# Will this change to a Trainium2 kernel pass its check?

The kernel runs 3 model parts in a row (qwen306, citri, f5) on the 8 cores of one Trainium2 chip. It is written with Tile and Bass and kept as a source tree under src/, which a build step joins into one file. The check builds it, runs it in the instruction-level simulator with the race detector on, and compares the outputs with a reference. The source before the change passes.

## The change

~~~diff
--- a/src/common/order.py
+++ b/src/common/order.py
@@ -10,7 +10,7 @@
         self.n += 1
         return Mark(self, self.n)
     def need(self, *marks):
-        for m in marks:
+        for m in (x for m in marks for x in (m if isinstance(m, list) else [m])):
             if m is not None and self.seen.get(m.lane, 0) < m.n:
                 self.engine.wait_ge(m.lane.sem, m.n)
                 self.seen[m.lane] = m.n
@@ -38,7 +38,8 @@
     def __exit__(self, *exc):
         if exc[0] is None:
             for t, mark in self.ends.values():
-                self.done.setdefault((mark.lane.sem, mark.n), []).append(t[:])
+                for m in mark if isinstance(mark, list) else [mark]:
+                    self.done.setdefault((m.lane.sem, m.n), []).append(t[:])
             for lane in (self.pe, self.act, self.dve, self.pool, self.sp, *self.dmas.values()):
                 if lane.n:
                     self.done.setdefault((lane.sem, lane.n), [])
--- a/src/common/stream.py
+++ b/src/common/stream.py
@@ -1,19 +1,31 @@
 from src.common.arena import BF16, P, RING
 from src.common.order import Section
 SEMS = 12
+PIECE = 2048
+UNDERWAY = 3
 class Item:
     def __init__(self, name, cols, parts):
         self.name, self.cols, self.parts = name, cols, parts
-        self.at = self.t = self.sem = self.mark = self.section = self.freed = None
+        self.at = self.t = self.mark = self.section = self.freed = None
+def pieces(item):
+    for view, src in item.parts:
+        out = view(item.t)
+        if len(out.shape) < 3:
+            yield out, src
+            continue
+        step = max(1, PIECE // (2 * out.shape[2]))
+        for k0 in range(0, out.shape[1], step):
+            k1 = min(k0 + step, out.shape[1])
+            yield out[:, k0:k1, :], src[:, k0:k1, :]
 class Stream:
     def __init__(self, kit):
         self.kit = kit
         self.sems = [kit.tc.alloc_semaphore(f"ring{i}") for i in range(SEMS)]
-        self.items, self.order, self.issued, self.head = {}, [], 0, 0
+        self.items, self.order, self.issued, self.head, self.sent = {}, [], 0, 0, 0
     def plan(self, loads, elsewhere={}):
         for name, cols, parts in loads:
             self.items[name] = item = Item(name, cols, parts)
-            item.at, item.sem = elsewhere.get(name), self.sems[len(self.order) % SEMS]
+            item.at = elsewhere.get(name)
             if item.at is None:
                 item.at = self.head if self.head + 2 * cols <= RING else 0
                 self.head = item.at + (2 * cols + 31) // 32 * 32
@@ -26,16 +38,20 @@
         with Section(self.kit, f"stream_{last}") as s:
             self.pump(s, last)
     def pump(self, s, last, engine=None):
+        underway = []
         while self.issued < len(self.order):
             item = self.order[self.issued]
-            self.issued += 1
+            self.issued, count = self.issued + 1, 0
             for before in self.overwritten(item):
                 assert before.freed, f"{item.name} would overwrite {before.name}, still in use"
                 if before.freed[0] is s:
                     s.sp.need(before.freed[1])
-            for view, src in item.parts:
-                item.mark = s.dma(item.sem, view(item.t), src, engine)
-            item.section = s
+            for out, src in pieces(item):
+                if engine is None:
+                    s.sp.need(*underway[: 1 - UNDERWAY][-1:])
+                underway.append(s.dma(self.sems[self.sent % SEMS], out, src, engine))
+                self.sent, count = self.sent + 1, count + 1
+            item.section, item.mark = s, underway[-min(count, UNDERWAY) :]
             s.ends_at(item.mark, item.t)
             if item.name == last:
                 return item
~~~

## Review

The diff rewrites Stream.pump so that an item is sent as one or more pieces on rotating semaphores, and item.mark becomes a list. This look reads the file before the change: how are marks, overwritten items and freed marks used around the hunk in src/common/stream.py?

~~~text
$ cat -n src/common/stream.py | sed -n '1,80p'
1	from src.common.arena import BF16, P, RING
2	from src.common.order import Section
3	SEMS = 12
4	class Item:
5	    def __init__(self, name, cols, parts):
6	        self.name, self.cols, self.parts = name, cols, parts
7	        self.at = self.t = self.sem = self.mark = self.section = self.freed = None
8	class Stream:
9	    def __init__(self, kit):
10	        self.kit = kit
11	        self.sems = [kit.tc.alloc_semaphore(f"ring{i}") for i in range(SEMS)]
12	        self.items, self.order, self.issued, self.head = {}, [], 0, 0
13	    def plan(self, loads, elsewhere={}):
14	        for name, cols, parts in loads:
15	            self.items[name] = item = Item(name, cols, parts)
16	            item.at, item.sem = elsewhere.get(name), self.sems[len(self.order) % SEMS]
17	            if item.at is None:
18	                item.at = self.head if self.head + 2 * cols <= RING else 0
19	                self.head = item.at + (2 * cols + 31) // 32 * 32
20	            item.t = self.kit.arena.at(f"w_{name}", [P, cols], BF16, item.at)
21	            self.order.append(item)
22	    def overwritten(self, item):
23	        end = item.at + 2 * item.cols
24	        return [o for o in self.order[: self.order.index(item)] if o.at < end and item.at < o.at + 2 * o.cols]
25	    def fill(self, last):
26	        with Section(self.kit, f"stream_{last}") as s:
27	            self.pump(s, last)
28	    def pump(self, s, last, engine=None):
29	        while self.issued < len(self.order):
30	            item = self.order[self.issued]
31	            self.issued += 1
32	            for before in self.overwritten(item):
33	                assert before.freed, f"{item.name} would overwrite {before.name}, still in use"
34	                if before.freed[0] is s:
35	                    s.sp.need(before.freed[1])
36	            for view, src in item.parts:
37	                item.mark = s.dma(item.sem, view(item.t), src, engine)
38	            item.section = s
39	            s.ends_at(item.mark, item.t)
40	            if item.name == last:
41	                return item
42	    def use(self, s, name):
43	        item = self.items[name]
44	        assert item.section is not None, f"{name} is not loaded yet"
45	        return item, (item.mark if item.section is s else None)
46	    def free(self, s, name, mark):
47	        self.items[name].freed = (s, mark)
48	        s.ends_at(mark, self.items[name].t)
~~~

The old pump put every part of an item on one semaphore and kept the last mark; use and free pass marks on. The new one rotates semaphores per piece and keeps up to three marks. How do Lane, Mark, need, dma and Section in src/common/order.py count, wait and end?

~~~text
$ cat -n src/common/order.py | sed -n '1,80p'
1	from typing import NamedTuple
2	class Mark(NamedTuple):
3	    lane: object
4	    n: int
5	class Lane:
6	    def __init__(self, engine, sem):
7	        self.engine, self.sem, self.n, self.seen = engine, sem, 0, {}
8	    def __call__(self, inst):
9	        inst.then_inc(self.sem, 1)
10	        self.n += 1
11	        return Mark(self, self.n)
12	    def need(self, *marks):
13	        for m in marks:
14	            if m is not None and self.seen.get(m.lane, 0) < m.n:
15	                self.engine.wait_ge(m.lane.sem, m.n)
16	                self.seen[m.lane] = m.n
17	class Section:
18	    def __init__(self, kit, name):
19	        self.kit, self.name, nc = kit, name, kit.nc
20	        self.pe = Lane(nc.tensor, kit.sems["pe"])
21	        self.act = Lane(nc.scalar, kit.sems["act"])
22	        self.dve = Lane(nc.vector, kit.sems["dve"])
23	        self.pool = Lane(nc.gpsimd, kit.sems["pool"])
24	        self.sp = Lane(nc.sync, kit.sems["sp"])
25	        self.dmas, self.ends, self.done = {}, {}, {}
26	    def __enter__(self):
27	        self.guard = self.kit.tc.tile_critical(name=self.name, done=self.done)
28	        self.guard.__enter__()
29	        return self
30	    def dma(self, sem, out, in_, engine=None):
31	        lane = self.dmas.setdefault(id(sem), Lane(None, sem))
32	        (engine or self.kit.nc.sync).dma_start(out=out, in_=in_).then_inc(sem, 16)
33	        lane.n += 16
34	        return Mark(lane, lane.n)
35	    def ends_at(self, mark, *tensors):
36	        for t in tensors:
37	            self.ends[id(t)] = (t, mark)
38	    def __exit__(self, *exc):
39	        if exc[0] is None:
40	            for t, mark in self.ends.values():
41	                self.done.setdefault((mark.lane.sem, mark.n), []).append(t[:])
42	            for lane in (self.pe, self.act, self.dve, self.pool, self.sp, *self.dmas.values()):
43	                if lane.n:
44	                    self.done.setdefault((lane.sem, lane.n), [])
45	        return self.guard.__exit__(*exc)
~~~

Lane.need waits per semaphore count; Section.dma adds 16 per transfer; __exit__ registers tensors under one mark each. Hazards: pieces sent with an engine argument skip the three-deep limit, and underway starts empty at each pump, so ring semaphores may be shared in flight. Which lines call pump, fill, use, free or plan?

~~~text
$ grep -rnE '\.pump\(|\.fill\(|\.use\(|\.free\(|\.plan\(|Stream\(|\.mark\b|\.sems\b' src
src/citri/mix.py:87:        items = [k.stream.use(s, f"cup{b}{g}") for g in range(3)]
src/citri/mix.py:112:            k.stream.free(s, f"cup{b}{j}", up[j])
src/citri/mix.py:142:        downs = [k.stream.use(s, f"cdown{b}{j}") for j in range(3)]
src/citri/mix.py:187:            k.stream.free(s, f"cdown{b}{j}", y[-1])
src/citri/gate.py:42:            k.stream.pump(s, fill)
src/citri/gate.py:47:        w, _ = k.stream.use(s, f"cse{b}")
src/citri/gate.py:77:        k.stream.free(s, f"cse{b}", last)
src/schedule.py:28:    k.stream.plan([*qplan.loads(k.ins), *blocks[0], *mod])
src/schedule.py:29:    k.stream.plan(blocks[1], cplan.PLACES)
src/schedule.py:30:    k.stream.plan(rest, fplan.PLACES)
src/schedule.py:42:    k.stream.fill("up2")
src/schedule.py:53:        k.stream.fill("cse1")
src/qwen306/start.py:11:        k.stream.pump(s, "wq")
src/qwen306/start.py:12:        k.stream.pump(s, "wv", nc.scalar)
src/qwen306/start.py:26:    k.stream.fill("wo3")
src/qwen306/mlp.py:21:            item, loaded = k.stream.use(s, f"{w}{j}")
src/qwen306/mlp.py:47:            k.stream.pump(s, fill)
src/qwen306/mlp.py:53:    item = [k.stream.use(s, f"down{j}") for j in range(GROUPS)]
src/qwen306/attention.py:54:            k.stream.pump(s, fill)
src/qwen306/late.py:21:        item, loaded = k.stream.use(s, f"{name}{g}")
src/qwen306/late.py:25:        m = self.mark(s, (name, g), s.pe(m))
src/qwen306/late.py:26:        k.stream.free(s, f"{name}{g}", m)
src/qwen306/late.py:34:        m = self.mark(s, ("silu", g), s.dve(nc.vector.scalar_tensor_tensor(out=sil[:], in0=sil[:], scalar=1.0, in1=self.four(bank), op0=ALU.add, op1=ALU.mult)))
src/qwen306/late.py:45:        items = [k.stream.use(s, f"down{j}")[0].t for j in range(HT // 4)]
src/qwen306/late.py:49:        m = self.mark(s, ("down", half), s.pe(m))
src/qwen306/late.py:51:            k.stream.free(s, f"down{j}", m)
src/qwen306/qkv.py:15:        self.w, self.scaled = {n: k.stream.use(s, f"w{n}")[0].t for n, _, _ in QKV}, {}
src/qwen306/qkv.py:153:            self.k.stream.free(s, f"w{name}", self.pe_q[7])
src/qwen306/oproj.py:23:    need = [k.stream.use(s, f"wo{j}") for j in range(4)]
src/qwen306/oproj.py:45:        k.stream.free(s, f"wo{j}", heads)
src/common/kit.py:11:        self.sems = {n: tc.alloc_semaphore(f"lane_{n}") for n in LANES}
src/common/kit.py:15:        self.stream = Stream(self)
src/common/stream.py:7:        self.at = self.t = self.sem = self.mark = self.section = self.freed = None
src/common/stream.py:11:        self.sems = [kit.tc.alloc_semaphore(f"ring{i}") for i in range(SEMS)]
src/common/stream.py:16:            item.at, item.sem = elsewhere.get(name), self.sems[len(self.order) % SEMS]
src/common/stream.py:27:            self.pump(s, last)
src/common/stream.py:37:                item.mark = s.dma(item.sem, view(item.t), src, engine)
src/common/stream.py:39:            s.ends_at(item.mark, item.t)
src/common/stream.py:45:        return item, (item.mark if item.section is s else None)
src/common/order.py:20:        self.pe = Lane(nc.tensor, kit.sems["pe"])
(69 lines in all)
~~~

The listing prints 40 of its 69 lines and no caller under src/f5. In one section, src/qwen306/start.py lines 11 and 12 pump up to wq, then up to wv with nc.scalar; the new code does not throttle the second pump, and it keeps at most three marks per item. What else does that section do, and which loads and waits stand around it?

~~~text
$ cat -n src/qwen306/start.py | sed -n '1,50p'
1	from src.common.order import Section
2	from src.f5.setup import load as f5_load
3	def start(k):
4	    nc, ins, q, c = k.nc, k.ins, k.q, k.consts
5	    x = ins["qwen306_x"]
6	    load_x = lambda s, i: s.dma(k.loads[i], q[f"xin{i}"][:], x[128 * i : 128 * (i + 1), :])
7	    with Section(k, "qwen_start") as s:
8	        c.build(s)
9	        ga = s.dma(k.loads[9], q["ga16"][:], ins["qwen306_g_a"].rearrange("(p k) -> p k", k=8), nc.scalar)
10	        xin = [load_x(s, 0)]
11	        k.stream.pump(s, "wq")
12	        k.stream.pump(s, "wv", nc.scalar)
13	        c.load_rows(s, k.loads[8], {n: ins[f"qwen306_{n}"] for n in ("g_qn", "g_kn", "g_m")}, 0, nc.scalar)
14	        nc.scalar.preload_act_table_set("natural_log_exp_and_others")
15	        xin += [load_x(s, i) for i in range(1, 4)]
16	        load = lambda sem, out, src: s.dma(k.loads[sem], out, src.rearrange("(i p) f -> p i f", p=128))
17	        cs, sn = load(10, q["cos"][:], ins["qwen306_cos"]), load(11, q["sin"][:], ins["qwen306_sin"])
18	        xin += [load_x(s, i) for i in range(4, 8)]
19	        for i in range(8):
20	            s.ends_at(xin[i], q[f"xin{i}"])
21	        s.ends_at(cs, q["cos"])
22	        s.ends_at(sn, q["sin"])
23	        s.dve.need(ga)
24	        m = s.dve(nc.vector.tensor_copy(q["ga"][:], q["ga16"][:]))
25	        s.ends_at(m, q["ga"], q["ga16"])
26	    k.stream.fill("wo3")
27	def vectors(k):
28	    ins, c = k.ins, k.consts
29	    with Section(k, "vectors") as s:
30	        vec = lambda b, names: {f"{n}{b}": ins[f"citri_{n}{b}"] for n in names}
31	        c.load_rows(s, k.loads[0], {n: v for b in (0, 1) for n, v in vec(b, ("taps", "g_a", "b_a", "b_down", "b_ex", "ls")).items()}, 1)
32	        f5 = {f"f5_{n}": ins[f"f5_{n}"] for n in ("cond", "b_mod", "b_q", "b_k", "b_v", "b_o", "b_up", "b_down")}
33	        f5_load(k, s)
34	        c.load_rows(s, k.loads[1], {**vec(0, ("b_up", "b_sq")), **vec(1, ("b_up", "b_sq")), **f5}, 2)
~~~

The count of pieces per item depends on the part views and their column counts. This look follows the names loads and PLACES from the plan lines in src/schedule.py: where are the load lists built, with which views and column counts?

~~~text
$ grep -rnE 'def loads|PLACES|lambda t|RING\b|QKV\b|rearrange|^def |HT =|GROUPS =' src/qwen306
src/qwen306/config.py:5:HT = HID // 128
src/qwen306/config.py:6:GROUPS = HID // 512
src/qwen306/output.py:3:def rows(k, lo, hi):
src/qwen306/output.py:5:def store(k, half):
src/qwen306/output.py:11:                nc.sync.dma_start(out=out[384:896, c0:c1].rearrange("(r t) d -> t r d", t=64), in_=y[0:64])
src/qwen306/output.py:14:                    nc.sync.dma_start(out=out[128 * tile : 128 * tile + 128, c0:c1].rearrange("(r t) d -> t r d", t=16), in_=y[64 + 16 * j : 80 + 16 * j])
src/qwen306/start.py:3:def start(k):
src/qwen306/start.py:9:        ga = s.dma(k.loads[9], q["ga16"][:], ins["qwen306_g_a"].rearrange("(p k) -> p k", k=8), nc.scalar)
src/qwen306/start.py:16:        load = lambda sem, out, src: s.dma(k.loads[sem], out, src.rearrange("(i p) f -> p i f", p=128))
src/qwen306/start.py:27:def vectors(k):
src/qwen306/mlp.py:11:def flat(ap):
src/qwen306/mlp.py:12:    return ap.rearrange("p k n -> p (k n)")
src/qwen306/mlp.py:13:def gate_up(k, s, h, hid, ready, second, extra=iter(()), late=None, fill=None):
src/qwen306/mlp.py:16:    four = lambda ap: ap.rearrange("p (k n) -> p k n", k=4)
src/qwen306/mlp.py:52:def down(k, s, hid, ready, groups, each):
src/qwen306/mlp.py:67:def own_pass(k):
src/qwen306/mlp.py:85:def partner_pass(k, x):
src/qwen306/mlp.py:100:def finish(k):
src/qwen306/mlp.py:114:            acc = ar.bank(bank)[:, 0 : EARLY * (c1 - c0)].rearrange("p (k n) -> p k n", n=EARLY)
src/qwen306/plan.py:3:QKV = (("q", 0, 256), ("k", 256, 128), ("v", 384, 128))
src/qwen306/plan.py:55:IN_RING = {f"y0all{i}": (at, [P, 8, c1 - c0], BF16) for i, (at, (c0, c1)) in enumerate(zip((40960, 47104, 53248), PIECES))}
src/qwen306/plan.py:56:def loads(ins):
src/qwen306/plan.py:58:        return lambda t: t[:].rearrange("p (k n) -> p k n", k=k)
src/qwen306/plan.py:60:        return w.rearrange("(k p) n -> p k n", p=P)
src/qwen306/plan.py:61:    out = [(f"w{w}", 8 * n, [(cut(8), ins[f"qwen306_w_{w}"].rearrange("(p k) n -> p k n", k=8))]) for w, _, n in QKV]
src/qwen306/attention.py:9:def place_of(q, i):
src/qwen306/attention.py:28:        return self.s.act(self.k.nc.scalar.copy(dst, acc.rearrange("p (h s t) -> p s h t", h=2, s=ns)))
src/qwen306/attention.py:41:            self.a = a = Attention(k, s, [i + 1 for i in ORDER], q, self.scores, self.collect, self.room, lambda u: u < 2 * EARLY or 7 in x.ev_r, lambda t: t in (LAST, LAST + 1), lambda kt: (x.ev_q[kt], x.ones), lambda: (a.exp[2 * EARLY - 1],))
src/qwen306/late.py:40:        m = s.dve(self.k.nc.vector.scalar_tensor_tensor(out=hid[:, 4 * g : 4 * g + 4, :].rearrange("p k n -> p (k n)"), in0=self.sil(g)[:], scalar=0.5, in1=self.four(bank), op0=ALU.mult, op1=ALU.mult))
src/qwen306/late.py:55:        acc = self.four(bank).rearrange("p (k n) -> p k n", k=4)
src/qwen306/late.py:62:def rows(k, s, lo, hi, bank, ready=None):
src/qwen306/late.py:75:def finish(k):
src/qwen306/qkv.py:5:from src.qwen306.plan import QKV
src/qwen306/qkv.py:14:        self.ssh = st[:, 32:56].rearrange("p (i h) -> p i h", h=3)
src/qwen306/qkv.py:15:        self.w, self.scaled = {n: k.stream.use(s, f"w{n}")[0].t for n, _, _ in QKV}, {}
src/qwen306/qkv.py:16:        self.ws = {n: k.q[f"ws{n}"] for n, _, _ in QKV}
src/qwen306/qkv.py:52:            self.ev_t[i] = s.dve(nc.vector.tensor_tensor(out=out, in0=bank.rearrange("p (k n) -> p k n", k=KT), in1=q["ga"][:].unsqueeze(2).to_broadcast([128, KT, 128]), op=ALU.mult))
src/qwen306/qkv.py:54:            self.ev_t[i] = s.dve(nc.vector.tensor_copy(out.rearrange("p k n -> p (k n)"), bank))
src/qwen306/qkv.py:74:        for name, _, n in QKV:
src/qwen306/qkv.py:102:        for name, at, n in QKV:
(48 lines in all)
~~~

In start.py the nc.scalar pump carries wk and wv; with 128 columns (plan.py line 61) the step is 2048 // 256 = 8, so one piece each, and wq makes two. Hazards open: pieces per pump, semaphore reuse across pumps and sections. What order, and which fill names, does src/schedule.py give?

~~~text
$ cat -n src/schedule.py | sed -n '1,75p'
1	from src.citri import output as citri_output
2	from src.citri import halo
3	from src.citri import plan as cplan
4	from src.citri.gate import gate
5	from src.citri.mix import block, sums
6	from src.common.arena import KEEP
7	from src.common.exchange import exchange
8	from src.common.kit import ACT, DVE, SP
9	from src.f5 import attention as f5_attention
10	from src.f5 import mlp as f5_mlp
11	from src.f5 import output as f5_output
12	from src.f5 import plan as fplan
13	from src.f5 import setup
14	from src.f5.config import PARTS
15	from src.qwen306 import late
16	from src.qwen306 import mlp as qmlp
17	from src.qwen306 import output as qwen_output
18	from src.qwen306 import plan as qplan
19	from src.qwen306.attention import Woven
20	from src.qwen306.oproj import own_x
21	from src.qwen306.start import start, vectors
22	def plans(k):
23	    plan = k.arena.plan
24	    k.q = plan(qplan.TABLE, "q") | plan(qplan.IN_RING, "q", 0)
25	    k.t = plan(cplan.TABLE, "c") | plan(cplan.IN_RING, "c", 0)
26	    k.f = plan(fplan.TABLE, "f") | plan(fplan.KEPT, "f", KEEP)
27	    blocks, (mod, rest) = cplan.loads(k.ins), fplan.loads(k.ins)
28	    k.stream.plan([*qplan.loads(k.ins), *blocks[0], *mod])
29	    k.stream.plan(blocks[1], cplan.PLACES)
30	    k.stream.plan(rest, fplan.PLACES)
31	    k.late = late.Late(k)
32	def run(k):
33	    plans(k)
34	    qwen(k)
35	    citri(k)
36	    f5(k)
37	def qwen(k):
38	    q = k.q
39	    start(k)
40	    k.rank(SP, ACT)
41	    own_x(k)
42	    k.stream.fill("up2")
43	    vectors(k)
44	    with exchange(k, q["mixRB"][:], q["mixRA"][:], sems=2) as x:
45	        Woven(k).run("cup01")
46	        for sem, half in enumerate("BA"):
47	            x.all_to_all([tuple(q[f"mix{side}{half}"][:].rearrange("p r h t -> p r (h t)") for side in "RS")], "R p S f -> S p R f", sem=sem)
48	    k.rank(DVE)
49	    qmlp.own_pass(k)
50	    with exchange(k, q["partR0"][:], q["partR1"][:], k.t["eA"][:], sems=3) as x:
51	        qmlp.partner_pass(k, x)
52	        qmlp.finish(k)
53	        k.stream.fill("cse1")
54	        halo.gather(k, x, 2)
55	def citri(k):
56	    t, f = k.t, k.f
57	    mod = (f["mod"][:].rearrange("p (r f) -> p r f", r=8), f["modS"][:], "R p f -> S p R f")
58	    with exchange(k, t["parts"][:], mod[0], sems=2) as x:
59	        block(k, 0)
60	        sums(k, x)
61	        x.all_gather(mod, sem=1)
62	    gate(k, 0, "fwo1")
63	    entry = [(f["hA"][:].rearrange("p r k t -> p r (k t)"), f["hS"][:].rearrange("p k t -> p (k t)"), "R p f -> S p R f"), (f["rsA"][:], f["rsS"][:], "R p f -> S p R f")]
64	    with exchange(k, t["parts"][:], *(out for out, _, _ in entry), sems=3) as x:
65	        block(k, 1)
66	        sums(k, x)
67	        gate(k, 1, None, lambda s: setup.prepare(k, s), lambda s, i, ready: setup.mean(k, s, i, ready))
68	        f5_attention.centre(k)
69	        x.gather_each(entry[0], sem=1)
70	        f5_attention.norm(k, lambda s: citri_output.own_rows(k, s), "fup3")
71	        x.gather_each(entry[1], sem=2, wait=True)
72	def f5(k):
73	    f, q, rows = k.f, k.q, (qwen_output.rows(k, 0, 64), citri_output.rows(k))
74	    with exchange(k, f["mA"][:], q["partRL"][:], *(out[:, 1:] for move in rows for out, _ in move), sems=5) as x:
75	        x.to_partner((q["partRL"][:], q["partSL"][:]), sem=4)
~~~

Schedule.py lines 39-42 and 53 put stream.fill sections between compute sections, and each Section starts its lane counts at 0 (order.py lines 7, 20-25 and 31). The ring semaphores now rotate per piece, so reuse across sections matters: where does the library define tile_critical, its done table and semaphore clearing?

~~~text
$ grep -rnE 'tile_critical|\bdone\b|sem_clear|clear_sem|def alloc_semaphore|_critical' lib/concourse
(library or docs, not printed)
~~~

The library grep pointed to lib/concourse/tile_rust.pyi, lines 734 and 849-854, the stubs of alloc_semaphore and tile_critical; the latter takes a done table from (semaphore, count) to lists of APs. This look asks what the pages in docs say about done, counts and when a section's semaphores restart.

~~~text
$ grep -rnE 'done=|alloc_semaphore|`done`' docs
(library or docs, not printed)
~~~

The docs grep pointed to lines 135-173 of docs/trainium-docs/programming-models/02-tile.md: counts are relative to a section's entry, and where several keys list one tile, it counts as finished only after every one of their values. What must hold of increments on a semaphore that two sections share, and for order between values in one section?

~~~text
$ cat -n docs/trainium-docs/programming-models/02-tile.md | sed -n '134,176p'
(library or docs, not printed)
~~~

Page 02-tile.md says that with done= an increment of a listed semaphore waits for the full count of the section before (line 157), that increments from other cores do not (line 174), and that the kernel has to list true values and keep other code off the semaphore (line 168). Reuse across sections by this core's own loads is therefore covered by Tile if those conditions hold. Item.mark from Stream.use is now a list: who consumes it, and which other pumps exist, f5 included?

~~~text
$ grep -rnE 'stream\.use|\.pump\(|stream\.fill|\bloaded\b|\bdowns\b|\bitems\[|\bitem\[|in need\b|\*need\b|need\[' src
src/citri/mix.py:87:        items = [k.stream.use(s, f"cup{b}{g}") for g in range(3)]
src/citri/mix.py:89:            s.pe.need(items[g][1])
src/citri/mix.py:91:                pairs = [(cols(blocks(items[g][0].t, CT)[:, kk, :], i), t["h"][:, kk, 0 : n + 1]) for kk in range(k0, k1)]
src/citri/mix.py:142:        downs = [k.stream.use(s, f"cdown{b}{j}") for j in range(3)]
src/citri/mix.py:143:        w = lambda kk, i: cols(blocks(downs[kk // 4][0].t, 4)[:, kk % 4, :], i)
src/citri/mix.py:150:            s.pe.need(gelu[g], downs[g][1])
src/citri/gate.py:42:            k.stream.pump(s, fill)
src/citri/gate.py:47:        w, _ = k.stream.use(s, f"cse{b}")
src/schedule.py:42:    k.stream.fill("up2")
src/schedule.py:53:        k.stream.fill("cse1")
src/qwen306/start.py:11:        k.stream.pump(s, "wq")
src/qwen306/start.py:12:        k.stream.pump(s, "wv", nc.scalar)
src/qwen306/start.py:26:    k.stream.fill("wo3")
src/qwen306/mlp.py:21:            item, loaded = k.stream.use(s, f"{w}{j}")
src/qwen306/mlp.py:22:            s.pe.need(loaded, *([read[j - 2], prod[j - 2]] if j > 1 else []))
src/qwen306/mlp.py:47:            k.stream.pump(s, fill)
src/qwen306/mlp.py:53:    item = [k.stream.use(s, f"down{j}") for j in range(GROUPS)]
src/qwen306/mlp.py:55:        pairs = [(cols(blocks(item[kk // 4][0].t, 4)[:, kk % 4, :], m8), hid[:, kk, :]) for kk in range(k0, k1)]
src/qwen306/mlp.py:98:        s.ends_at(last, q["hidP"], *(k.stream.items[f"down{j}"].t for j in range(GROUPS)))
src/qwen306/mlp.py:126:        s.ends_at(last, q["hidO"], *(k.stream.items[f"down{j}"].t for j in range(GROUPS)))
src/qwen306/attention.py:54:            k.stream.pump(s, fill)
src/qwen306/late.py:21:        item, loaded = k.stream.use(s, f"{name}{g}")
src/qwen306/late.py:22:        s.pe.need(loaded)
src/qwen306/late.py:45:        items = [k.stream.use(s, f"down{j}")[0].t for j in range(HT // 4)]
src/qwen306/late.py:47:            pairs = [(cols(blocks(items[kk // 4], 4)[:, kk % 4, :], 4 * half + i), hid[:, kk, :]) for kk in range(HT)]
src/qwen306/qkv.py:15:        self.w, self.scaled = {n: k.stream.use(s, f"w{n}")[0].t for n, _, _ in QKV}, {}
src/qwen306/oproj.py:23:    need = [k.stream.use(s, f"wo{j}") for j in range(4)]
src/qwen306/oproj.py:30:                pairs = [(cols(blocks(need[kk // 4][0].t, 4)[:, kk % 4, :], m8), q[name][:, kk // 2, kk % 2, :]) for kk in range(OT)]
src/qwen306/oproj.py:31:                m = chain(s, cols(bank, m8 - lo, 64), pairs, [need[kk // 4][1] for kk in range(OT)])
src/common/stream.py:15:            self.items[name] = item = Item(name, cols, parts)
src/common/stream.py:27:            self.pump(s, last)
src/common/stream.py:43:        item = self.items[name]
src/common/stream.py:44:        assert item.section is not None, f"{name} is not loaded yet"
src/common/stream.py:47:        self.items[name].freed = (s, mark)
src/common/stream.py:48:        s.ends_at(mark, self.items[name].t)
src/build.py:83:        """scopes: the local names of the enclosing functions; top: whether n runs when the module is loaded."""
src/build.py:175:    def needs(a, b, seen):  # whether loading a needs b loaded first
src/f5/mlp.py:23:    wo = [k.stream.use(s, f"fwo{j}") for j in range(2)]
src/f5/mlp.py:35:                k.stream.pump(s, "fdown3")
src/f5/mlp.py:67:    items = [k.stream.use(s, f"fup{g}") for g in range(4)]
(54 lines in all)
~~~

The uses shown pass item.mark as one argument to need (mix.py 89 and 150, mlp.py 22, late.py 22), which flattens one level; oproj.py line 31 hands a list to chain. Two hazards stay open: how chain takes its list, and whether every part view matches its source in shape. Which lines define these?

~~~text
$ grep -rnE 'cut\(|def chain|in needs|needs\[|\[1\] for|lambda t: t|return w\.|return \w+\.rearrange|def loads' src
src/citri/plan.py:42:def loads(ins):
src/citri/plan.py:43:    def cut(k):
src/citri/plan.py:44:        return lambda t: t[:, 0:3072].rearrange("p (k n) -> p k n", k=k)
src/citri/plan.py:46:        return w.rearrange("(k p) n -> p k n", p=P)
src/citri/plan.py:49:            yield f"cup{b}{j}", 3072, [(cut(6), rows(ins[f"citri_w_up{b}"][:, 512 * j : 512 * (j + 1)]))]
src/citri/plan.py:51:            yield f"cdown{b}{j}", 3072, [(cut(4), rows(ins[f"citri_w_down{b}"][512 * j : 512 * (j + 1), :]))]
src/citri/plan.py:53:            (lambda t: t[:, 0:576].rearrange("p (k n) -> p k n", k=6), rows(ins[f"citri_w_sq{b}"])),
src/citri/plan.py:54:            (lambda t: t[0:96, 576:1344], ins[f"citri_w_ex{b}"][:, :]),
src/qwen306/mlp.py:12:    return ap.rearrange("p k n -> p (k n)")
src/qwen306/plan.py:56:def loads(ins):
src/qwen306/plan.py:57:    def cut(k):
src/qwen306/plan.py:58:        return lambda t: t[:].rearrange("p (k n) -> p k n", k=k)
src/qwen306/plan.py:60:        return w.rearrange("(k p) n -> p k n", p=P)
src/qwen306/plan.py:61:    out = [(f"w{w}", 8 * n, [(cut(8), ins[f"qwen306_w_{w}"].rearrange("(p k) n -> p k n", k=8))]) for w, _, n in QKV]
src/qwen306/plan.py:63:        out.append((f"wo{j}", 4096, [(cut(4), rows(ins["qwen306_w_o"][512 * j : 512 * (j + 1), :]))]))
src/qwen306/plan.py:66:            out.append((f"{w}{j}", 4096, [(cut(8), rows(ins[f"qwen306_w_{w}"][:, 512 * j : 512 * (j + 1)]))]))
src/qwen306/plan.py:68:        out.append((f"down{j}", 4096, [(cut(4), rows(ins["qwen306_w_down"][512 * j : 512 * (j + 1), :]))]))
src/qwen306/attention.py:41:            self.a = a = Attention(k, s, [i + 1 for i in ORDER], q, self.scores, self.collect, self.room, lambda u: u < 2 * EARLY or 7 in x.ev_r, lambda t: t in (LAST, LAST + 1), lambda kt: (x.ev_q[kt], x.ones), lambda: (a.exp[2 * EARLY - 1],))
src/qwen306/qkv.py:137:            nc.vector.tensor_tensor(out=cut(t1, 0, 128), in0=cut(qk, 0, 128), in1=wide(a, 0, 128), op=ALU.mult)
src/qwen306/qkv.py:138:            nc.vector.tensor_tensor(out=cut(t2, 0, 64), in0=cut(qk, 64, 128), in1=wide(b, 0, 64), op=ALU.mult)
src/qwen306/qkv.py:139:            m = s.dve(nc.vector.tensor_tensor(out=cut(t2, 64, 128), in0=cut(qk, 0, 64), in1=wide(b, 64, 128), op=ALU.mult))
src/qwen306/oproj.py:31:                m = chain(s, cols(bank, m8 - lo, 64), pairs, [need[kk // 4][1] for kk in range(OT)])
src/common/mm.py:1:def chain(s, acc, pairs, ready=None, first=True, more=False):
src/f5/plan.py:56:def loads(ins):
src/f5/plan.py:57:    def cut(k, a=0, b=None):
src/f5/plan.py:58:        return lambda t: t[:].rearrange("p (k n) -> p k n", k=k)[:, :, a:b]
src/f5/plan.py:60:        return w.rearrange("(k p) n -> p k n", p=P)
src/f5/plan.py:61:    mod = [(f"fmod{j}", 3072, [(cut(4), rows(ins["f5_w_mod"][512 * j : 512 * (j + 1), :]))]) for j in range(2)]
src/f5/plan.py:62:    qkv = ("fqkv", 3072, [(cut(8, 128 * j, 128 * (j + 1)), rows(ins[f"f5_w_{n}"])) for j, n in enumerate("qkv")])
src/f5/plan.py:63:    wo = [(f"fwo{j}", 4096, [(cut(4), rows(ins["f5_w_o"][512 * j : 512 * (j + 1), :]))]) for j in range(2)]
src/f5/plan.py:64:    up = [(f"fup{j}", 4096, [(cut(8), rows(ins["f5_w_up"][:, 512 * j : 512 * (j + 1)]))]) for j in range(4)]
src/f5/plan.py:65:    down = [(f"fdown{j}", 4096, [(cut(4), rows(ins["f5_w_down"][512 * j : 512 * (j + 1), :]))]) for j in range(4)]
~~~

The plan files pair three-dimensional views with three-dimensional sources, except for the second part at citri/plan.py line 54, which is two-dimensional on both sides and is sent whole; chain is defined in mm.py line 1, its body still unread. src/build.py joins the files, so new names could clash: are pieces, PIECE or UNDERWAY used elsewhere, how does the build treat names, and how does chain pass ready to need?

~~~text
$ grep -rnE '\b(pieces|PIECE|UNDERWAY|underway)\b|need\(.*ready|in ready|ready\[|clash|collid|renam|SystemExit' src
src/citri/gate.py:26:        s.pe.need(ready)
src/citri/gate.py:67:            s.dve.need(ready)
src/citri/halo.py:37:    s.dve.need(ready)
src/qwen306/mlp.py:56:        return chain(s, cols(k.arena.bank(bank), m8 - c0, EARLY), pairs, [ready[kk // 4] for kk in range(k0, k1)], first=not k0, more=k1 < HT)
src/qwen306/mlp.py:57:    early = HT - 4 if ready[-1] else 0
src/qwen306/late.py:64:    s.pe.need(ready)
src/common/mm.py:4:            s.pe.need(ready[i])
src/common/norm.py:6:        s.pe.need(ready[i * len(ready) // len(tiles)] if ready else None)
src/common/norm.py:13:        s.pe.need(ready[i])
src/common/norm.py:30:    s.pe.need(ready)
src/common/consts.py:47:        s.pe.need(*ready)
src/common/attend.py:13:        self.s.pe.need(*ready)
src/common/softmax.py:10:    s.dve.need(*ready)
src/f5/setup.py:39:    s.pe.need(ready)
src/f5/setup.py:89:    s.pe.need(ready)
src/f5/attention.py:67:    s.sp.need(ready[0])
src/f5/attention.py:70:    k.stream.free(s, "fqkv", ready[2])
src/f5/attention.py:71:    s.ends_at(ready[2], f["hA"])
src/f5/attention.py:72:    bias(0, ready[0], 1.0)
src/f5/attention.py:73:    bias(1, ready[1], SCALE)
src/f5/attention.py:76:    read = bias(2, ready[2], 1.0)
src/f5/attention.py:127:        s.pe.need(self.exp[i], ready, self.out.get(i - 2))
~~~

The names pieces, PIECE and UNDERWAY appear nowhere in src/ before the change, and chain passes one entry of ready to need (mm.py line 4), so a list of marks is flattened. No clash shows. Chains' other lines and the surroundings of the pumps in gate, attention and both mlp files stay unread.

## Verdict

1. The change sends each load in one or more pieces, rotates the 12 ring semaphores per piece, lets SP wait for the piece three back where no engine is passed, and keeps at most three marks per item. Formerly one semaphore and its last count guarded an item.
2. Unlisted early piece: wo has 4 pieces (1024 columns, step 1). Before piece 4 goes out, SP has waited for piece 1; the marks cover pieces 2 to 4. Where several keys list one tile, Tile takes it as finished only after every one of their values (02-tile.md line 147). Closed.
3. The nc.scalar pump is not throttled, but start.py line 12 sends wk and wv there: 128 columns, step 8, one piece each, so no mark is lost. Closed.
4. Shared semaphore: within a pump, piece k+12 follows SP's wait for piece k+9, hence k. The start section sends 2+1+1 = 4 pieces, below 12. Across sections with done=, this core's increments of a listed semaphore wait for the full count of the section before (lines 157 and 174). Closed, if the unread pumps run once per section, which is likely.
5. Mark lists: need receives them singly (mix.py 89 and 150, mlp.py 22, late.py 22, mm.py 4). Views and sources match in the printed plan lines.
6. Overwrites keep their freed waits before an item's first piece; bytes are unmoved.
7. Deadlock weighs most: SP now stalls inside the pumps. It waits for transfers it has already issued, so a cycle is unlikely; the surroundings of gate.py 42, attention.py 54 and f5/mlp.py 35 were not read, so this stays open.

Forecast: passes.

## The check

~~~text
tile_stack_qwen306_citri_f5.py: 34 modules, 2119 lines
Relative error of output 0 in the simulator: 3.097e-03
Relative error of output 1 in the simulator: 3.607e-03
Relative error of output 2 in the simulator: 4.467e-03
1 passed
~~~

## What the pass rests on

The check passed, so no hazard of the trace fires in this run. The wait for the piece three back carries semaphore reuse and perhaps the short mark list. Which race would be reported first without that wait; where do the docs describe the semaphore-race rule?

~~~text
$ grep -rnE 'SemaphoreRace|semaphore race|race detector' docs
(library or docs, not printed)
~~~

The docs lines matched by the grep, SKILL.md 145 among them, do not show the rule for semaphore races, nor which race would come first. This look asks where lib defines the semaphore race error and what condition its text states.

~~~text
$ grep -rnE 'SemaphoreRace|semaphore race|RaceCondition' lib/concourse
(library or docs, not printed)
~~~

The lib grep pointed to race_detector.pyi lines 41-42, where SemaphoreRace is a kind of RaceCondition; the detector's condition did not show, so which race comes first stays unknown. This patch removes the wait on the piece three back and nothing else: does the kernel then race, and on a semaphore or on memory?

The need call in Stream.pump holds SP until the piece three back has landed. That wait makes piece k land before piece k+12 raises the same ring semaphore. Without it, stream_wo3 sends 4 tiles of 4 pieces, 16 on 12 semaphores, so a wait for 16 on a reused semaphore could be met by either of two pieces, and piece 1 of each tile has no mark of its own in the list.

~~~diff
--- a/src/common/stream.py
+++ b/src/common/stream.py
@@ -47,8 +47,6 @@
                 if before.freed[0] is s:
                     s.sp.need(before.freed[1])
             for out, src in pieces(item):
-                if engine is None:
-                    s.sp.need(*underway[: 1 - UNDERWAY][-1:])
                 underway.append(s.dma(self.sems[self.sent % SEMS], out, src, engine))
                 self.sent, count = self.sent + 1, count + 1
             item.section, item.mark = s, underway[-min(count, UNDERWAY) :]
~~~

The build should succeed and the simulator should stop with a race error: likely a SemaphoreRace on a ring semaphore in the first stream section, otherwise a RaceCondition on the first piece of a weight tile such as w_wo0.

~~~text
tile_stack_qwen306_citri_f5.py: 34 modules, 2117 lines
E   concourse.bass_interp.WorkerRaceCondition: Worker process crashed during simulation: 1 (exit code 1), 2 (exit code 1), 3 (exit code 1), 4 (exit code 1), 5 (exit code 1), 6 (exit code 1), 7 (exit code 1), 8 (exit code 1)
E   Worker 1 raised bass_rust.SemaphoreRace: PE (I-25852) waits for semaphore $128 ring10 >= 32, which can be met by SP (I-419) (incremented it to 32) and also by SP (I-419) (incremented it to 32), SP (I-431) (incremented it to 48), SP (I-1540) (incremented it to 80): on hardware the wait may pass after either.
E   (The other workers' errors are in this exception's `raised`, and on stderr.)
1 failed
~~~

## Why

In src/common/stream.py the changed pump spreads pieces over 12 ring semaphores in rotation. Where no engine is passed, SP waits for the piece three back before it sends the next, so piece k has landed before piece k+12 of that pump goes out on the same semaphore. The changed kernel passed. With that wait alone removed, worker 1 raised SemaphoreRace: PE's wait for ring10 >= 32 could be met by SP I-419, and also by I-419, I-431 and I-1540. The message names neither section nor tile. The runs do not isolate whether that wait also lets an item's last three marks cover its earlier pieces.

In these runs, rotating per piece held with SP's wait and failed without it; the earlier source, which rotated per item, passed without that wait.

Read before the verdict: src/common/stream.py:1-80, src/common/order.py:1-80, src/qwen306/start.py:1-50, src/schedule.py:1-75, docs/trainium-docs/programming-models/02-tile.md:134-176.
